# Will this change to a Trainium2 kernel pass its check?

The kernel runs 3 model parts in a row (whispd, granmoe, helium) on the 8 cores of one Trainium2 chip. It is written with Tile and Bass and kept as a source tree under src/, which a build step joins into one file. The check builds it, runs it in the instruction-level simulator with the race detector on, and compares the outputs with a reference. The source before the change passes.

## The change

~~~diff
--- a/src/granmoe/combine.py
+++ b/src/granmoe/combine.py
@@ -6,14 +6,16 @@
     wait(k, k.dve, ("moe.y", 1))
     k.dve.tensor_copy(out=t.part_m[:, 0:512], in_=k.ps[0][:, :]).then_inc(k.sem("moe.part"), 1)
     wait(k, k.act, ("moe.y", 2))
-    k.act.copy(out=t.part_m[:, 512:1024], in_=k.ps[1][:, :]).then_inc(k.sem("moe.part"), 1)
+    k.act.copy(out=t.part_m[:, 512:736], in_=k.ps[1][:, 0:224]).then_inc(k.sem("moe.part"), 1)
+    wait(k, k.dve, ("moe.y", 2))
+    k.dve.tensor_copy(out=t.part_m[:, 736:1024], in_=k.ps[1][:, 224:512]).then_inc(k.sem("moe.part"), 1)
 def scatter_helium(k):
-    wait(k, k.pool, ("moe.part", 2))
+    wait(k, k.pool, ("moe.part", 3))
     exchange.scatter(k, "x2_in", k.t.x2_in[:], k.t.part_m[1:49:2, :], "R (S i) c -> S (R i) c")
 def gather_helium(k):
     t = k.t
     exchange.landed(k, k.pe, "x2_in")
-    wait(k, k.pe, ("moe.part", 2))
+    wait(k, k.pe, ("moe.part", 3))
     for c in range(8):
         last = chain(k.pe, k.ps[2][:, 3 * c : 3 * c + 3], [(t.x2_in[:, c:1024:8], t.fold3[:])], opens=c == 0)
     last.then_inc(k.sem("x2.pe"), 1)
--- a/src/granmoe/experts.py
+++ b/src/granmoe/experts.py
@@ -51,13 +51,12 @@
     wait(k, k.pe, ("moe.hid_t", e + 1))
     if e == 0:
         residual(k)
-    for n in (0, 1):
-        for c in range(4):
-            if n == 0:
-                need(k, k.pe, index, f"wd{e}.{c}")
+    for c in range(4):
+        need(k, k.pe, index, f"wd{e}.{c}")
+        for n in (0, 1):
             last = chain(k.pe, k.ps[n][:, :], [(t.hidden_t[:, e % 2, c, :], getattr(t, f"wd{e}")[:, c, 512 * n : 512 * n + 512])])
-        if e == EXPERTS - 1:
-            last.then_inc(k.sem("moe.y"), 1)
+            if e == EXPERTS - 1 and c == 3:
+                last.then_inc(k.sem("moe.y"), 1)
 def emit(k, index):
     products(k, 0, ORDERS[0][:4], index)
     tokens.sums(k)
--- a/src/helium/attend.py
+++ b/src/helium/attend.py
@@ -11,7 +11,7 @@
     wait(k, k.pe, ("hel.dve", 5), ("hel.act", 4))
     chain(k.pe, k.ps[3][0:PAIRS, 0:B], [(flat(t.q_rot), t.k_new[:])], opens=True).then_inc(k.sem("hel.s"), 1)
     for b in range(B):
-        last = chain(k.pe, k.ps[2][:, b:PAIRS:32], [(t.keys_t[:, b, 0:E], t.q_rot[:, :, b])], opens=b == 0)
+        last = chain(k.pe, k.ps[2][:, b:PAIRS:32], [(t.keys_t[:, b, :], t.q_rot[:, :, b])], opens=b == 0)
     last.then_inc(k.sem("hel.pe"), 1)
     wait(k, k.dve, ("hel.s", 1))
     k.dve.scalar_tensor_tensor(out=t.newest[:], in0=k.ps[3][0:PAIRS, 0:B], scalar=1.0, in1=t.batch[:], op0=MUL, op1=MUL, accum_out=t.s_new[:]).then_inc(h, 1)
--- a/src/helium/cache.py
+++ b/src/helium/cache.py
@@ -31,5 +31,6 @@
     engine = k.act if n == 1 else k.dve
     wait(k, engine, ("cache.turned", n + 1), ("mlp.down", 2))
     copy = engine.copy if n == 1 else engine.tensor_copy
-    copy(out=t.keys_t[:, GROUP * n : GROUP * n + GROUP, 0:E], in_=bank[:, :].rearrange("e (b s) -> e b s", b=GROUP)).then_inc(k.sem("cache.copied" if n == 1 else "cache.copied_dve"), 1)
+    out = t.keys_t[:].rearrange("e b s -> e (b s)").rearrange("e (p i) -> e i p", i=24)[:, GROUP * n : GROUP * n + GROUP, :]
+    copy(out=out, in_=bank[:, :].rearrange("e (i p) -> e i p", i=GROUP)).then_inc(k.sem("cache.copied" if n == 1 else "cache.copied_dve"), 1)
 
--- a/src/helium/loads.py
+++ b/src/helium/loads.py
@@ -9,9 +9,10 @@
         rows += [(out[odd:128:2, :], src) for odd in (0, 1)]
     return rows
 def caches(k):
-    out = []
-    for name in ("k", "v"):
-        src, dst = k.ins[f"helium_{name}_past"].rearrange("b o s e -> s (b o) e"), getattr(k.t, name + "_cache")
+    t, out = k.t, []
+    for name, pattern in (("k", "b o s e -> (b o s) e"), ("v", "b o s e -> s (b o) e")):
+        src, dst = k.ins[f"helium_{name}_past"].rearrange(pattern), getattr(t, name + "_cache")
+        src = src.rearrange("(p i) e -> p i e", i=24) if name == "k" else src
         out += [Load(f"{name}_cache.{n}", dst[:, 8 * n : 8 * n + 8, :], src[:, 8 * n : 8 * n + 8, :], READ_OUT) for n in range(3)]
     return out
 def weights(k):
--- a/src/helium/plan.py
+++ b/src/helium/plan.py
@@ -9,7 +9,7 @@
     ("k_cache", [128, 24, 128], BF16),
     ("v_cache", [128, 24, 128], BF16),
     ("woh", [128, 16, 256], BF16),
-    ("keys_t", [128, 24, 130], BF16),
+    ("keys_t", [128, 24, 128], BF16),
     ("q_rot", [128, 2, 32], BF16),
     ("x2_in", [24, 1024], BF16),
     ("x2", [24, 1024], BF16),
--- a/src/pace.py
+++ b/src/pace.py
@@ -1,7 +1,7 @@
 from src.common.stream import RING
 STEPS = (
     ("wco.0", 6, ()),
-    ("wup.2", 8, (("kv.vals", 6),)),
+    ("wup.4", 8, (("kv.vals", 6),)),
     ("wd0.0", 8, (("cross.mix_t", 1),)),
     ("wd1.0", 8, (("mlp.part", 2),)),
     ("wd1.2", 8, (("hand.act", 1), ("hand.dve", 1))),
--- a/src/schedule.py
+++ b/src/schedule.py
@@ -90,8 +90,8 @@
         cross_kv.values_copied(k, i)
         if i == 2:
             out_proj.seed_x(k, index)
-        if i % 2:
-            cross_kv.piece(k, i // 2)
+        if i != 2:
+            cross_kv.piece(k, max(i - 2, 0))
         if i == 3:
             cross_q.seed(k)
             norms.other_gains(k)
@@ -155,7 +155,7 @@
     output.emit(k, index)
 def settle_whispd(k):
     within = exchange.WITHIN
-    exchange.left(k, k.pool, ("heads", within), *((f"kv.in{n}", 2 * exchange.ACROSS) for n in range(len(cross_kv.PIECES))), ("heads2", within), ("slices", within))
+    exchange.left(k, k.pool, ("heads", within), *((f"kv.in{n}", count) for n, count in enumerate(cross_kv.ARRIVED)), ("heads2", within), ("slices", within))
     exchange.left_by_some(k, "y0t", 2 * within, handover.READERS)
     exchange.left_by_some(k, "y0", 8, handover.READERS)
     exchange.left_by_some(k, "y0_rest", 8, handover.OTHERS)
--- a/src/whispd/cross_attn.py
+++ b/src/whispd/cross_attn.py
@@ -5,7 +5,7 @@
 from src.common.order import wait
 from src.common.transpose import turn
 from src.whispd.config import E, HEADS, ROWS, SCALE, TILES, WIDE
-from src.whispd.cross_kv import values
+from src.whispd.cross_kv import ARRIVED, values
 ROUNDS = 3
 ORDER = tuple((h, j) for h in range(HEADS) for j in range(ROUNDS))
 RING = 2
@@ -15,8 +15,8 @@
     bank = k.ps[2 + n % RING]
     if n < ORDER.index((0, j)) + 1:
         wait(k, k.pe, *(((("cq.act", 2), ("kv.keys", 8), ("consts.below", 12)), (("kv.keys", 12),), ())[j]))
-        for piece in ((), (0,), (1, 2))[j]:
-            exchange.landed(k, k.pe, f"kv.in{piece}", 2 * exchange.ACROSS)
+        if j:
+            exchange.landed(k, k.pe, f"kv.in{j - 1}", ARRIVED[j - 1])
     if n >= RING:
         wait(k, k.pe, ("cross.max", n - RING + 1))
     chain(k.pe, bank[0:ROWS, :].rearrange("q (i r) -> q i r", i=4), [(t.queries_c[:, h, :], t.keys_c[:, 4 * j : 4 * j + 4, h, :])], opens=True).then_inc(k.sem("cross.s"), 1)
--- a/src/whispd/cross_kv.py
+++ b/src/whispd/cross_kv.py
@@ -7,7 +7,8 @@
 from src.whispd.config import E, HEADS, WIDE
 from src.whispd.qkv import pair_and_third
 OWN = 6
-PIECES = ((0, 2), (2, 4), (4, 6))
+PIECES = ((0, 2, 0), (2, 4, 1), (4, 5, 1), (5, 6, 1))
+ARRIVED = [2 * exchange.ACROSS * sum(n == m for _, _, m in PIECES) for n in (0, 1)]
 KEYS = (6, 0, 6, 5, 6, 5)
 VALUES = (0, 2, 3, 2, 3, 2)
 def values(t, i):
@@ -44,10 +45,10 @@
     by_head = k.ps[VALUES[i]][:, 0:192].rearrange("r (h e) -> r h e", h=HEADS)
     k.act.copy(out=values(k.t, i)[:, :, 0:E], in_=by_head).then_inc(k.sem("kv.vals"), 1)
 def piece(k, n):
-    t, (lo, hi) = k.t, PIECES[n]
+    t, (lo, hi, count) = k.t, PIECES[n]
     wait(k, k.pool, ("kv.keys", 2 * hi), ("kv.vals", hi))
     flat = lambda ap: ap.rearrange("p i h e -> p (i h e)")
-    exchange.across_halves(k, f"kv.in{n}", [
+    exchange.across_halves(k, f"kv.in{count}", [
         (flat(t.keys_c[0:E, OWN + lo : OWN + hi]), flat(t.keys_c[0:E, lo:hi])),
         tuple(t.values_c[:, a + lo : a + hi].rearrange("p i w -> p (i w)") for a in (OWN, 0)),
     ])
--- a/src/whispd/mlp.py
+++ b/src/whispd/mlp.py
@@ -5,7 +5,7 @@
 from src.common.prenorm import ORDER, ready
 from src.common.stream import need
 from src.whispd.config import B_DOWN, B_UP, ROWS
-from src.whispd.cross_kv import PIECES
+from src.whispd.cross_kv import ARRIVED
 from src.whispd.out_proj import HALVES
 def seed(k):
     t = k.t
@@ -26,7 +26,7 @@
             last = chain(k.pe, _hidden(k, m), [(t.wup[:, c, 128 * m : 128 * m + 128], t.h_t[:, c, 0:96])])
         if m % 3 == 2:
             last.then_inc(k.sem("mlp.up"), 1)
-    exchange.left(k, k.act, *((f"kv.in{n}", 2 * exchange.ACROSS) for n in range(len(PIECES))))
+    exchange.left(k, k.act, *((f"kv.in{n}", count) for n, count in enumerate(ARRIVED)))
     for i in range(2):
         wait(k, k.act, ("mlp.up", i + 1))
         k.act.activation(out=t.hid_t[:, 3 * i : 3 * i + 3, :], in_=k.ps[4 + i][:, 0:288].rearrange("f (m q) -> f m q", m=3), func=FN.Gelu_apprx_tanh).then_inc(k.sem("mlp.act"), 1)
~~~

## Review

The diff touches combine, experts, attend, cache, loads, plan, pace, schedule, cross_attn, cross_kv and mlp. Which files does src/ hold, so that each side of the change can be located?

~~~text
$ wc -l src/*
    1 src/NAME
  206 src/build.py
   35 src/common/arena.py
   39 src/common/consts.py
   23 src/common/context.py
   51 src/common/exchange.py
   15 src/common/kinds.py
    9 src/common/matmul.py
    3 src/common/order.py
   16 src/common/plan.py
   61 src/common/prenorm.py
   20 src/common/routes.py
   15 src/common/softmax.py
   27 src/common/stream.py
    6 src/common/tables.py
    6 src/common/transpose.py
    7 src/common/vectors.py
    3 src/common/warm.py
   45 src/granmoe/combine.py
    9 src/granmoe/config.py
   75 src/granmoe/experts.py
   20 src/granmoe/fold.py
   19 src/granmoe/loads.py
   36 src/granmoe/plan.py
   38 src/granmoe/tokens.py
   69 src/helium/attend.py
   34 src/helium/cache.py
   10 src/helium/config.py
   30 src/helium/loads.py
   30 src/helium/output.py
   54 src/helium/plan.py
   44 src/helium/qkv.py
   29 src/helium/tokens.py
   29 src/main.py
   16 src/pace.py
  171 src/schedule.py
   29 src/whispd/biases.py
   13 src/whispd/config.py
  102 src/whispd/cross_attn.py
   53 src/whispd/cross_kv.py
   24 src/whispd/cross_q.py
   45 src/whispd/handover.py
   45 src/whispd/loads.py
   48 src/whispd/mlp.py
   34 src/whispd/norms.py
   29 src/whispd/out_proj.py
   62 src/whispd/plan.py
   42 src/whispd/qkv.py
   66 src/whispd/self_attn.py
 1893 total
~~~

The listing showed src/whispd/cross_kv.py at 53 lines, the home of PIECES. How are keys_c and values_c written, banked and sent to the other half, and which semaphores count each step there?

~~~text
$ cat -n src/whispd/cross_kv.py | sed -n '1,53p'
1	from src.common import exchange
2	from src.common.matmul import chain
3	from src.common.order import wait
4	from src.common.stream import need
5	from src.common.transpose import turn
6	from src.whispd import biases
7	from src.whispd.config import E, HEADS, WIDE
8	from src.whispd.qkv import pair_and_third
9	OWN = 6
10	PIECES = ((0, 2), (2, 4), (4, 6))
11	KEYS = (6, 0, 6, 5, 6, 5)
12	VALUES = (0, 2, 3, 2, 3, 2)
13	def values(t, i):
14	    return t.values_c[:, i, 0 : HEADS * WIDE].rearrange("p (h e) -> p h e", h=HEADS)
15	def turned(k, i, index):
16	    t = k.t
17	    need(k, k.pe, index, f"mem.{(0, 1, 1, 3, 3, 3)[i]}")
18	    wait(k, k.pe, ("kv.mem_t", i))
19	    turn(k.pe, [(k.pb[7][:, c * 128 : c * 128 + 128], t.mem[:, i, c:768:6]) for c in range(6)], t.ident).then_inc(k.sem("kv.turned"), 1)
20	def lifted(k, i):
21	    t = k.t
22	    wait(k, k.act, ("kv.turned", i + 1), ("kv.pv", max(i - 1, 0)))
23	    k.act.copy(out=t.mem_t[:, i % 2], in_=k.pb[7][:, 0:768].rearrange("p (c r) -> p c r", c=6)).then_inc(k.sem("kv.mem_t"), 1)
24	def product_keys(k, i, index):
25	    t, ps, mem_t = k.t, k.ps[KEYS[i]], k.t.mem_t[:, i % 2]
26	    if i == 0:
27	        need(k, k.pe, index, "wck.0")
28	        wait(k, k.pe, ("bias.dve", 2))
29	    wait(k, k.pe, ("kv.keys", max(2 * i - 2, 0)), ("kv.mem_t", i + 1))
30	    for n, (out, cols) in enumerate(pair_and_third(ps, 128)):
31	        last = chain(k.pe, out, [(t.wck[:, c, cols], mem_t[:, c, :]) for c in range(6)], opens=n == 0)
32	    last.then_inc(k.sem("kv.pk"), 1)
33	def product_values(k, i, index):
34	    t, mem_t = k.t, k.t.mem_t[:, i % 2]
35	    if i == 0:
36	        need(k, k.pe, index, "wcv.0")
37	    wait(k, k.pe, ("kv.vals", max(i - 1, 0)), ("kv.mem_t", i + 1))
38	    chain(k.pe, k.ps[VALUES[i]][:, 0:192], [(mem_t[:, c, :], t.wcv[:, c, :]) for c in range(6)], opens=True).then_inc(k.sem("kv.pv"), 1)
39	def keys_copied(k, i):
40	    wait(k, k.dve, ("kv.pk", i + 1), ("bias.dve", 2))
41	    biases.keys_out(k, k.t.keys_c[0:E, i], k.ps[KEYS[i]], 0, 128, k.sem("kv.keys"))
42	def values_copied(k, i):
43	    wait(k, k.act, ("kv.pv", i + 1))
44	    by_head = k.ps[VALUES[i]][:, 0:192].rearrange("r (h e) -> r h e", h=HEADS)
45	    k.act.copy(out=values(k.t, i)[:, :, 0:E], in_=by_head).then_inc(k.sem("kv.vals"), 1)
46	def piece(k, n):
47	    t, (lo, hi) = k.t, PIECES[n]
48	    wait(k, k.pool, ("kv.keys", 2 * hi), ("kv.vals", hi))
49	    flat = lambda ap: ap.rearrange("p i h e -> p (i h e)")
50	    exchange.across_halves(k, f"kv.in{n}", [
51	        (flat(t.keys_c[0:E, OWN + lo : OWN + hi]), flat(t.keys_c[0:E, lo:hi])),
52	        tuple(t.values_c[:, a + lo : a + hi].rearrange("p i w -> p (i w)") for a in (OWN, 0)),
53	    ])
~~~

The listing showed src/common/exchange.py at 51 lines, called by the pieces and the settle function. What do across_halves, landed and left do with semaphores, and how large are ACROSS and WITHIN?

~~~text
$ cat -n src/common/exchange.py | sed -n '1,51p'
1	from src.common import routes
2	LANDED = 16
3	EACH = 8
4	WITHIN = 4 * EACH
5	ACROSS = 16
6	ROOT = 0
7	def meet(k):
8	    k.pool.remote_sem_update_broadcast(k.sem("meet"), k.sem("meet.left"), replica_group_size=8)
9	def gather(k, name, out, src, pattern, **sizes):
10	    return k.pool.remote_dma_broadcast_einops(out, src, k.sem(name), k.sem(name + ".left"), repeat=pattern, sizes=sizes or None)
11	def scatter(k, name, out, src, pattern, **sizes):
12	    return k.pool.remote_dma_broadcast_einops(out, src, k.sem(name), k.sem(name + ".left"), rearrange=pattern, sizes=sizes or None)
13	def within_half(k, name, out_src):
14	    for arm, rank in routes.arms(k):
15	        for to in routes.by_distance(rank, range(routes.half(rank), 8, 2)):
16	            routes.send(k, arm, to, routes.engines(rank, to), *out_src(routes.group(rank), routes.group(to)), name)
17	def across_halves(k, name, moves):
18	    for arm, rank in routes.arms(k):
19	        for out, src in moves:
20	            routes.send(k, arm, rank ^ 1, routes.ALL, out, src, name)
21	def to_all(k, name, out_src_of_rank):
22	    for arm, rank in routes.arms(k):
23	        if move := out_src_of_rank(rank):
24	            for to in routes.by_distance(rank, range(8)):
25	                routes.send(k, arm, to, routes.engines(rank, to), *move, name)
26	def to_root(k, name, out_src_of_rank):
27	    for arm, rank in routes.arms(k):
28	        if move := out_src_of_rank(rank):
29	            routes.send(k, arm, ROOT, routes.engines(rank, ROOT), *move, name)
30	def landed(k, engine, name, count=LANDED):
31	    engine.wait_ge(k.sem(name), count)
32	def left(k, engine, *sends):
33	    for name, count in sends:
34	        engine.wait_ge(k.sem(name + ".left"), count)
35	def at_root(k, *arrivals):
36	    for _, rank in routes.arms(k):
37	        if rank == ROOT:
38	            for name, count in arrivals:
39	                landed(k, k.pool, name, count)
40	def out(k, name):
41	    k.pool.nop().then_inc(k.sem(f"out.{name}"), 1)
42	def left_by_some(k, name, count, ranks):
43	    for _, rank in routes.arms(k):
44	        if rank in ranks:
45	            left(k, k.pool, (name, count))
46	def blank_elsewhere(k, *tensors):
47	    for _, rank in routes.arms(k):
48	        for i, tensor in enumerate(tensors if rank != ROOT else ()):
49	            k.pool.wait_ge(k.sem("blank"), i)
50	            k.pool.memset(tensor[:], 0.0).then_inc(k.sem("blank"), 1)
51	            k.pool.wait_ge(k.sem("blank"), i + 1)
~~~

exchange.py lines 1 to 21 give ACROSS 16 and one send per move, so piece counts 32 and 96 look due; cross_kv.py line 48 guards each piece. The diff reorders the down products in experts.py and signals moe.y inside the loop. Which waits, banks and readers does src/granmoe/experts.py show around those products?

~~~text
$ cat -n src/granmoe/experts.py | sed -n '1,75p'
1	from src.common import exchange
2	from src.common.kinds import FN, MUL, ds
3	from src.common.matmul import chain
4	from src.common.order import wait
5	from src.common.stream import need
6	from src.common.transpose import turn
7	from src.granmoe import fold, tokens
8	from src.granmoe.config import EXPERTS
9	from src.granmoe.loads import block
10	ORDERS = (tokens.ORDER, *((2, 3, 4, 5, 0, 1),) * (EXPERTS - 1))
11	def products(k, e, slots, index):
12	    t, ring, order = k.t, e % 2, ORDERS[e]
13	    seen = {(w, block(slot)) for w in ("wg", "wu") for slot in order[: order.index(slots[0])]}
14	    for slot in slots:
15	        if e == 0:
16	            wait(k, k.pe, ("mlp.act", 2), ("mlp.part", 2))
17	            tokens.ready(k, k.pe, slot)
18	        if slot == 0:
19	            wait(k, k.pe, ("moe.fd", 4 * e + 4))
20	        for w, bank, done, used in (("wg", 4, "moe.g", "moe.silu"), ("wu", 6, "moe.u", "moe.hid")):
21	            if slot == order[0] and e >= 2:
22	                wait(k, k.pe, (used, e - 1))
23	            if (w, block(slot)) not in seen:
24	                need(k, k.pe, index, f"{w}{e}.{block(slot)}")
25	                seen.add((w, block(slot)))
26	            last = k.pe.matmul(k.ps[bank + ring][:, :], lhsT=t.h_m[:, slot, 0:128], rhs=getattr(t, f"{w}{e}")[:, slot, :], start=slot == order[0], stop=slot == order[-1], skip_group_check=True)
27	            if slot == order[-1]:
28	                last.then_inc(k.sem(done), 1)
29	def hidden(k, e):
30	    t, ring = k.t, e % 2
31	    wait(k, k.act, ("moe.g", e + 1), ("moe.hid", max(e - 1, 0)), ("moe.rs", 2))
32	    k.act.activation(out=t.silu[:, ring, :], in_=k.ps[4 + ring][:, :], func=FN.Silu, scale=t.moe_rstd[:, 0:1]).then_inc(k.sem("moe.silu"), 1)
33	    wait(k, k.dve, ("moe.u", e + 1), ("moe.silu", e + 1), ("moe.t", max(e - 1, 0)), ("moe.gated", 1))
34	    k.dve.scalar_tensor_tensor(out=t.hidden[:, ring, :], in0=k.ps[6 + ring][:, :], scalar=t.gated[:, e : e + 1], in1=t.silu[:, ring, :], op0=MUL, op1=MUL).then_inc(k.sem("moe.hid"), 1)
35	def turned(k, e):
36	    t, ring = k.t, e % 2
37	    wait(k, k.pe, ("moe.hid", e + 1), ("moe.hid_t", max(e - 1, 0)))
38	    turn(k.pe, [(k.pb[2 + ring][:, 128 * c : 128 * c + 128], t.hidden[:, ring, c:512:4]) for c in range(4)], t.ident).then_inc(k.sem("moe.t"), 1)
39	    wait(k, k.dve, ("moe.t", e + 1))
40	    if e == 0:
41	        exchange.left(k, k.dve, *((name, exchange.WITHIN) for name in ("slices", "heads", "heads2")))
42	    k.dve.tensor_copy(out=t.hidden_t[:, ring], in_=k.pb[2 + ring][:, 0:512].rearrange("f (c t) -> f c t", c=4)).then_inc(k.sem("moe.hid_t"), 1)
43	def residual(k):
44	    t = k.t
45	    wait(k, k.pe, ("consts.dve", 9), ("hand.act", 1), ("hand.dve", 1))
46	    place = t.strip[:, ds(k.at.pe_place, 128)]
47	    for out, lo, opens in ((k.ps[0][:, 0:512], 0, True), (k.ps[1][:, 0:256], 512, True), (k.ps[1][:, 256:512], 0, False)):
48	        chain(k.pe, out, [(place, t.own[:, lo : lo + out.shape[-1]])], opens)
49	def down(k, e, index):
50	    t = k.t
51	    wait(k, k.pe, ("moe.hid_t", e + 1))
52	    if e == 0:
53	        residual(k)
54	    for n in (0, 1):
55	        for c in range(4):
56	            if n == 0:
57	                need(k, k.pe, index, f"wd{e}.{c}")
58	            last = chain(k.pe, k.ps[n][:, :], [(t.hidden_t[:, e % 2, c, :], getattr(t, f"wd{e}")[:, c, 512 * n : 512 * n + 512])])
59	        if e == EXPERTS - 1:
60	            last.then_inc(k.sem("moe.y"), 1)
61	def emit(k, index):
62	    products(k, 0, ORDERS[0][:4], index)
63	    tokens.sums(k)
64	    products(k, 0, ORDERS[0][4:], index)
65	    hidden(k, 0)
66	    for e in range(1, EXPERTS):
67	        products(k, e, ORDERS[e][:4], index)
68	        turned(k, e - 1)
69	        products(k, e, ORDERS[e][4:], index)
70	        hidden(k, e)
71	        if e + 1 < EXPERTS:
72	            fold.expert(k, e + 1, index)
73	        down(k, e - 1, index)
74	    turned(k, EXPERTS - 1)
75	    down(k, EXPERTS - 1, index)
~~~

The diff splits the drain of bank 1 in combine.py between two engines and raises moe.part to 3. What do the rest of src/granmoe/combine.py and its waits show about readers of part_m?

~~~text
$ cat -n src/granmoe/combine.py | sed -n '1,45p'
1	from src.common import exchange
2	from src.common.matmul import chain
3	from src.common.order import wait
4	def part(k):
5	    t = k.t
6	    wait(k, k.dve, ("moe.y", 1))
7	    k.dve.tensor_copy(out=t.part_m[:, 0:512], in_=k.ps[0][:, :]).then_inc(k.sem("moe.part"), 1)
8	    wait(k, k.act, ("moe.y", 2))
9	    k.act.copy(out=t.part_m[:, 512:1024], in_=k.ps[1][:, :]).then_inc(k.sem("moe.part"), 1)
10	def scatter_helium(k):
11	    wait(k, k.pool, ("moe.part", 2))
12	    exchange.scatter(k, "x2_in", k.t.x2_in[:], k.t.part_m[1:49:2, :], "R (S i) c -> S (R i) c")
13	def gather_helium(k):
14	    t = k.t
15	    exchange.landed(k, k.pe, "x2_in")
16	    wait(k, k.pe, ("moe.part", 2))
17	    for c in range(8):
18	        last = chain(k.pe, k.ps[2][:, 3 * c : 3 * c + 3], [(t.x2_in[:, c:1024:8], t.fold3[:])], opens=c == 0)
19	    last.then_inc(k.sem("x2.pe"), 1)
20	    wait(k, k.dve, ("x2.pe", 1))
21	    k.dve.tensor_copy(out=t.x2_own_t[:], in_=k.ps[2][:, 0:24]).then_inc(k.sem("x2.dve"), 1)
22	    wait(k, k.pool, ("x2.dve", 1))
23	    exchange.gather(k, "x2t", t.x2_t[:], t.x2_own_t[:], "R p x -> S p R x")
24	    for n in (0, 1):
25	        chain(k.pe, k.ps[n][0:3, :], [(t.fold3[:], t.x2_in[:, 512 * n : 512 * n + 512])], opens=True).then_inc(k.sem("x2.pe"), 1)
26	    wait(k, k.act, ("x2.pe", 2))
27	    k.act.copy(out=t.x2_own[:, 0:512], in_=k.ps[0][0:3, :]).then_inc(k.sem("x2.act"), 1)
28	    wait(k, k.dve, ("x2.pe", 3))
29	    k.dve.tensor_copy(out=t.x2_own[:, 512:1024], in_=k.ps[1][0:3, :]).then_inc(k.sem("x2.dve"), 1)
30	    wait(k, k.pool, ("x2.act", 1), ("x2.dve", 2))
31	    exchange.gather(k, "x2", t.x2[:], t.x2_own[:], "R i c -> S (R i) c")
32	def scattered(k):
33	    exchange.landed(k, k.pool, "x2t")
34	    exchange.scatter(k, "y1_in", k.t.y1_in[:], k.t.part_m[:], "R (S i) c -> S (R i) c")
35	def output(k):
36	    t = k.t
37	    exchange.landed(k, k.pe, "y1_in")
38	    wait(k, k.pe, ("x2.act", 1), ("x2.dve", 2))
39	    for n in (0, 1):
40	        chain(k.pe, k.ps[n][0:16, :], [(t.fold16[:], t.y1_in[:, 512 * n : 512 * n + 512])], opens=True).then_inc(k.sem("y1.pe"), 1)
41	    for n in (0, 1):
42	        wait(k, k.act, ("y1.pe", n + 1))
43	        k.act.copy(out=t.y1_own[:, 512 * n : 512 * n + 512], in_=k.ps[n][0:16, :]).then_inc(k.sem("y1.act"), 1)
44	    wait(k, k.pool, ("y1.act", 2))
45	    exchange.to_root(k, "y1", lambda rank: (t.y1[16 * rank : 16 * rank + 16], t.y1_own[:]))
~~~

New pieces wait kv.keys 10 at hi=5, which needs ordered increments. Which engines increment kv.keys in keys_out of src/whispd/biases.py?

~~~text
$ cat -n src/whispd/biases.py | sed -n '1,29p'
1	from src.common.kinds import ADD
2	from src.common.matmul import row
3	from src.common.order import wait
4	from src.whispd.config import B_CK, B_CV, B_K, B_V, E
5	def keys(k):
6	    t, dve, bank = k.t, k.dve, k.ps[6]
7	    for n, first in enumerate((B_CK, B_K)):
8	        for h in range(3):
9	            at, column = E if h == 1 else 0, 3 * n + h
10	            last = row(k.pe, bank[at : at + E, column : column + 1], t.rows[0:1, first + h * E : first + h * E + E], t.ones[0:1, 0:1], opens=column < 2)
11	    last.then_inc(k.sem("bias.pe"), 1)
12	    wait(k, dve, ("bias.pe", 1))
13	    by_head = bank[:, 0:6].rearrange("e (n h) -> e n h", n=2)
14	    for some, heads in ((slice(0, E), slice(0, 3, 2)), (slice(E, 2 * E), slice(1, 2))):
15	        dve.tensor_copy(out=t.k_bias[some, :, heads], in_=by_head[some, :, heads]).then_inc(k.sem("bias.dve"), 1)
16	def values(k):
17	    t, bank = k.t, k.ps[1]
18	    wait(k, k.pe, ("vec.values", 32))
19	    for n, first in enumerate((B_CV, B_V)):
20	        last = row(k.pe, bank[:, 192 * n : 192 * n + 192], t.ones[0:1, 0:128], t.rows[0:1, first : first + 192], opens=n == 0)
21	    last.then_inc(k.sem("bias.pe"), 1)
22	    wait(k, k.dve, ("bias.pe", 2))
23	    k.dve.tensor_copy(out=t.v_bias[:].rearrange("p n v -> p (n v)"), in_=bank[:, 0:384]).then_inc(k.sem("bias.dve"), 1)
24	def keys_out(k, out, bank, n, width, sem):
25	    t, dve = k.t, k.dve
26	    both = bank[0:E, 0 : 2 * width].rearrange("e (h r) -> e h r", h=2)
27	    wide = t.k_bias[0:E, n, 0:3:2].rearrange("e (h o) -> e h o", o=1).broadcast_to([E, 2, width])
28	    dve.tensor_tensor(out=out[:, 0:3:2, :], in0=both, in1=wide, op=ADD).then_inc(sem, 1)
29	    dve.tensor_scalar(out=out[:, 1, :], in0=bank[E : 2 * E, 0:width], scalar1=t.k_bias[E : 2 * E, n, 1:2], scalar2=None, op0=ADD).then_inc(sem, 1)
~~~

biases.py lines 28 and 29 keep kv.keys on DVE. What do the lines of src/main.py show about how the schedule is run?

~~~text
$ cat -n src/main.py | sed -n '1,29p'
1	from src import schedule
2	from src.common import arena
3	from src.common import plan as shared
4	from src.common.context import Context
5	from src.granmoe import config as granmoe
6	from src.granmoe import plan as granmoe_plan
7	from src.helium import config as helium
8	from src.helium import plan as helium_plan
9	from src.whispd import config as whispd
10	from src.whispd import plan as whispd_plan
11	def input_shard_spec():
12	    return {**whispd.SPEC, **granmoe.SPEC, **helium.SPEC}
13	def tile_stack_whispd_granmoe_helium_kernel(tc, ins, outs):
14	    nc = tc.nc
15	    slab, banks = arena.slab(nc)
16	    with slab, banks as psum:
17	        k = Context(tc, ins, psum, shared.PLACES + whispd_plan.PLACES + granmoe_plan.PLACES + helium_plan.PLACES)
18	        with_y0 = {name for name, *_ in whispd_plan.PLACES}
19	        by_sign = {"y0": [], "y1": [], "y2": [], "all": [psum[:, :]]}
20	        for name, tensor in vars(k.t).items():
21	            by_sign["y0" if name in with_y0 else name if name in by_sign else "all"].append(tensor[:])
22	        done = {(k.sem("out." + sign), 1): tensors for sign, tensors in by_sign.items()}
23	        with tc.tile_critical(name="stack", done=done):
24	            schedule.emit(k)
25	        y0, y1, y2 = outs
26	        nc.sync.dma_start(out=y0[0:128, :], in_=k.t.y0[:])
27	        nc.scalar.dma_start(out=y0[128:192, :], in_=k.t.y0_rest[:])
28	        nc.scalar.dma_start(out=y1[:, :], in_=k.t.y1[:])
29	        nc.sync.dma_start(out=y2[:, :], in_=k.t.y2[:].rearrange("b r c -> b (r c)"))
~~~

The shared read of bank 1 raises the grain of the race detector. Which lib files hold code on races or overlap tests?

~~~text
$ grep -rnE 'race_detect|RaceDetect|data race|same bank|overlap.*(bytes|range|stride)|class .*Race' lib/concourse
(library or docs, not printed)
~~~

The grep pointed to race_detector.pyi lines 41 to 54 for the race classes. What counts as a conflict on one PSUM bank, and does shared reading qualify?

~~~text
$ cat -n lib/concourse/race_detector.pyi | sed -n '1,74p'
(library or docs, not printed)
~~~

race_detector.pyi lines 44 to 49 say that unordered accesses of two engines to the same bank and 32-partition quadrant of PSUM conflict even when both read; combine.py after the change has ACT and DVE both reading bank 1 after moe.y 2. Do docs/ state the same rule and its exceptions?

~~~text
$ grep -rnE 'PsumBankConflict|PSUM_COLLISION|[Ss]ame (PSUM )?bank|one PSUM bank|bank conflict|bank collision|PSUM bank' docs
(library or docs, not printed)
~~~

The docs grep pointed to memories/02-psum.md lines 183 to 206: the detector enforces the bank rule by bank and quadrant whatever the bytes. Do those lines exempt two reads, or a pair of ACT and DVE, on one bank?

~~~text
$ cat -n docs/trainium-docs/memories/02-psum.md | sed -n '183,212p'
(library or docs, not printed)
~~~

The psum page, lines 183 to 206, exempts neither reads nor the ACT and DVE pair: when two different engines touch the same quadrant of a bank and nothing puts them in order, the detector raises PsumBankConflict. main.py line 23 puts the schedule in tile_critical, so hand-written waits likely carry all order. Does the check stop on bank 1 in combine.part?

## Verdict

1. combine.part: before, ACT alone drained ps[1] after moe.y 2, and DVE drained ps[0]. Now ACT reads ps[1][:, 0:224] and DVE reads ps[1][:, 224:512]. Each waits only for moe.y 2 from PE; neither waits for moe.part from the other. Both reads span 128 partitions of one bank. Disjoint columns do not help: race_detector.pyi lines 44 to 49 and the psum page's rule count reads. This fires, likely as PsumBankConflict.
2. experts.down: the products stay on PE but now alternate between banks 0 and 1 for each c, and moe.y still rises for bank 0, then bank 1, after the last product of each. Closed.
3. part_m: pool and PE wait for moe.part 3, the sum of three increments. Closed.
4. kv.in: 32 and 96 equal one and three pieces of two sends of 16; keys_out raises kv.keys on DVE alone, so 10 means five tiles. Closed.

Forecast: data race.

## The check

~~~text
tile_stack_whispd_granmoe_helium.py: 47 modules, 1739 lines
E   concourse.bass_interp.WorkerRaceCondition: Worker process crashed during simulation: 1 (exit code 1), 2 (exit code 1), 3 (exit code 1), 4 (exit code 1), 5 (exit code 1), 6 (exit code 1), 7 (exit code 1), 8 (exit code 1)
E   Worker 1 raised bass_rust.PsumBankConflict: PSUM bank conflict (core 0): DVE READ(banks) and the earlier Activation READ(banks) both use PSUM bank 1, partitions 0-31, and nothing orders them: the earlier instruction is Activation instruction #83 and engine DVE is only synchronized with Activation instructions through #82. Two engines may not access one 2048-byte PSUM bank within the same 32-partition quadrant at the same time, reads included and whether or not their bytes overlap (here partitions 0-127 on Activation and 0-127 on DVE): the bank is one single-ported RAM per partition and the hardware does not arbitrate. On trn2 the NEFF runs to completion and NRT reports TRAINIUM_NC_ERROR_TYPE_PSUM_COLLISION (NRT_EXEC_COMPLETED_WITH_ERR, code 1004), a colliding read can return corrupted data and a colliding Activation or DVE write is mostly dropped; measured for every pairing of a PE write, an Activation read or write and a DVE read or write in one block, clean across quadrants and across banks. Order the two with a semaphore wait, or put them on different banks. (neuron-cc's sched
E   Prior Instruction I-27092 : ACT TensorCopy wait:S[moe.y]>=2 out=[dt.bfloat16@timed_kernel/part_m_175_set+512:[[1024, 128], [1, 224]]] in=[dt.float32@banks_set+512:[[4096, 128], [1, 224]]]  update:S[moe.part]++1 layer=timed_kernel
E   Current Instruction I-27094 : DVE TensorCopy wait:S[moe.y]>=2 out=[dt.bfloat16@timed_kernel/part_m_175_set+736:[[1024, 128], [1, 288]]] in=[dt.float32@banks_set+736:[[4096, 128], [1, 288]]]  update:S[moe.part]++1 layer=timed_kernel
E   Prior READ AP: PhysicalAccessPattern(ap=[[4096, 128], [1, 224]], offset=512, dtype=dt.float32, dynamic_ap_info=None, memref='banks', memsetref='banks_set', shape_register=None, bass_ap=None)
E   Current READ AP: PhysicalAccessPattern(ap=[[4096, 128], [1, 288]], offset=736, dtype=dt.float32, dynamic_ap_info=None, memref='banks', memsetref='banks_set', shape_register=None, bass_ap=None)
E   Prior Instruction Traceback:
E     File "test_sim_stack_whispd_granmoe_helium.py", line 1161, in test_tile_stack_whispd_granmoe_helium
E       _rtest()
E     File "test_sim_stack_whispd_granmoe_helium.py", line 867, in test_tile_stack_whispd_granmoe_helium
E       _ret = tile_stack_whispd_granmoe_helium_kernel(tc, ins, outs)
E     File "src/main.py:24, in tile_stack_whispd_granmoe_helium_kernel
E       schedule__emit(k)
E     File "src/schedule.py:19, in schedule__emit
E       schedule__granmoe(k, index)
E     File "src/schedule.py:134, in schedule__granmoe
E       granmoe_combine__part(k)
E     File "src/granmoe/combine.py:9, in granmoe_combine__part
E       k.act.copy(out=t.part_m[:, 512:736], in_=k.ps[1][:, 0:224]).then_inc(k.sem("moe.part"), 1)
E   Current Instruction Traceback:
E     File "test_sim_stack_whispd_granmoe_helium.py", line 1161, in test_tile_stack_whispd_granmoe_helium
E       _rtest()
E     File "test_sim_stack_whispd_granmoe_helium.py", line 867, in test_tile_stack_whispd_granmoe_helium
E       _ret = tile_stack_whispd_granmoe_helium_kernel(tc, ins, outs)
E     File "src/main.py:24, in tile_stack_whispd_granmoe_helium_kernel
E       schedule__emit(k)
E     File "src/schedule.py:19, in schedule__emit
E       schedule__granmoe(k, index)
E     File "src/schedule.py:134, in schedule__granmoe
E       granmoe_combine__part(k)
E     File "src/granmoe/combine.py:11, in granmoe_combine__part
E       k.dve.tensor_copy(out=t.part_m[:, 736:1024], in_=k.ps[1][:, 224:512]).then_inc(k.sem("moe.part"), 1)
E   (The other workers' errors are in this exception's `raised`, and on stderr.)
1 failed
~~~

## Finding the cause

The run showed PsumBankConflict between combine.py line 9 on ACT and line 11 on DVE, both reading bank 1 behind moe.y 2. DVE's second copy can wait for moe.part 2, its own first increment plus ACT's. Does that order clear the conflict, and does any further fault show?

The message names PSUM bank 1: ACT's copy at combine.py line 9 reads columns 0:224 of ps[1], and DVE's tensor_copy at line 11 reads columns 224:512. Both hold only a wait on moe.y 2, so PE's last product releases both, and DVE is synchronized with ACT only through instruction 82, one before the copy. Each spans partitions 0-127, so every quadrant is shared, and reads count. The change set it off by adding lines 10 and 11. Before, ACT drained the bank alone. A wait on moe.part 2 orders them: the two increments are DVE's first copy and ACT's, and the third can come from line 11 only after that wait. ACT's 224 columns can still run beside DVE's bank 0 copy.

~~~diff
--- a/src/granmoe/combine.py
+++ b/src/granmoe/combine.py
@@ -7,7 +7,7 @@
     k.dve.tensor_copy(out=t.part_m[:, 0:512], in_=k.ps[0][:, :]).then_inc(k.sem("moe.part"), 1)
     wait(k, k.act, ("moe.y", 2))
     k.act.copy(out=t.part_m[:, 512:736], in_=k.ps[1][:, 0:224]).then_inc(k.sem("moe.part"), 1)
-    wait(k, k.dve, ("moe.y", 2))
+    wait(k, k.dve, ("moe.y", 2), ("moe.part", 2))
     k.dve.tensor_copy(out=t.part_m[:, 736:1024], in_=k.ps[1][:, 224:512]).then_inc(k.sem("moe.part"), 1)
 def scatter_helium(k):
     wait(k, k.pool, ("moe.part", 3))
~~~

The conflict on bank 1 should be gone, since DVE reads it after ACT's increment, and moe.part still ends at 3 for the pool and PE waits. The kernel likely passes, unless the interleaved keys_t writes or the unread cache shape raise a second fault.

~~~text
tile_stack_whispd_granmoe_helium.py: 47 modules, 1739 lines
Relative error of output 0 in the simulator: 4.685e-03
Relative error of output 1 in the simulator: 5.387e-03
Relative error of output 2 in the simulator: 6.384e-03
1 passed
~~~

## Why

In src/granmoe/combine.py the change split the drain of PSUM bank 1 into part_m: ACT reads ps[1][:, 0:224] at line 9, and DVE reads ps[1][:, 224:512] at line 11. Both copies waited on moe.y 2 and neither waited for the other. Worker 1 raised PsumBankConflict on bank 1, naming these two reads, partitions 0-127 on each engine, and stating that reads count whether or not their bytes overlap. Adding moe.part 2 to DVE's wait, reached by DVE's first copy and ACT's copy, was the whole patch, and that run passed.

In combine.part, bank 1 held when ACT alone drained it, and again when DVE's share waited for ACT's increment of moe.part; it failed when the two engines' reads shared only the wait on moe.y 2.

Read before the verdict: src/whispd/cross_kv.py:1-53, src/common/exchange.py:1-51, src/granmoe/experts.py:1-75, src/granmoe/combine.py:1-45, src/whispd/biases.py:1-29, src/main.py:1-29, lib/concourse/race_detector.pyi:1-74, docs/trainium-docs/memories/02-psum.md:183-212.
